# Will this change to a Trainium2 kernel pass its check?

The kernel runs 3 model parts in a row (whispe, codegen350, persimmon) on the 8 cores of one Trainium2 chip. It is written with Tile and Bass and kept as a source tree under src/, which a build step joins into one file. The check builds it, runs it in the instruction-level simulator with the race detector on, and compares the outputs with a reference. The source before the change passes.

## The change

~~~diff
--- a/src/codegen350/mlp.py
+++ b/src/codegen350/mlp.py
@@ -1,5 +1,5 @@
 from src.common.arena import Banks
-from src.common.env import ACT, BF16, F32, P, RANKS
+from src.common.env import ACT, ALU, BF16, F32, P, RANKS
 from src.common.hot import Hot, hidden_jobs
 from src.common.mlp import Partial, hidden, total
 from src.codegen350 import config as C
@@ -26,13 +26,10 @@
         st, x = self.st, self.env.exchange
         yield from self.sum.add([(st.w_o[:, 0, :], st.mix[:, _cols(self.b)])], False, True)
         x.scatter(x.inbox.parts[self.b][:], self.part[:].rearrange("p s f -> p (s f)"))
-def finish(env, st, y0, b, bank):
-    own = slice(b * C.BLOCK, (b + 1) * C.BLOCK)
+def finish(env, st, b, bank):
     ps = env.arena.bank(bank, [P, C.KT, C.BLOCK], F32, "c_sum")
-    total(env, ps[:], env.exchange.inbox.parts[b][:].rearrange("p r (k i) -> p r k i", i=C.BLOCK), env.consts.ident, [y0[:, :, own]])
-    for ct in range(C.KT):
-        env.bias.onto_features("c.b_down", ps[:, ct, :], ct, True)
-    env.nc.vector.tensor_copy(st.y1[:, :, own], ps[:])
+    total(env, ps[:], env.exchange.inbox.parts[b][:].rearrange("p r (k i) -> p r k i", i=C.BLOCK), env.consts.ident)
+    env.nc.vector.tensor_tensor(st.y1[:, :, b * C.BLOCK : (b + 1) * C.BLOCK], ps[:], st.resid[:, b, :, :], op=ALU.add)
 def rows_out(env, st, bank):
     nc, y1 = env.nc, env.exchange.inbox.y1
     ps = env.arena.bank(bank, [C.OWN, C.DIM], BF16, "c_rows")
--- a/src/codegen350/norm_in.py
+++ b/src/codegen350/norm_in.py
@@ -1,4 +1,4 @@
-from src.common.env import F32, P
+from src.common.env import ALU, F32, P
 from src.common.norms import norm_columns
 from src.codegen350 import config as C
 def norm_in(env, st, pool, y0, b, bank):
@@ -6,4 +6,6 @@
     sums = env.arena.bank(bank, [P, 2, C.BLOCK], F32, "c_ln")
     send = lambda _: env.exchange.gather(box.h[b][:].rearrange("p r k i -> p r (k i)"), st.h_own[:, b, :, :].rearrange("p k i -> p (k i)"))
     yield from norm_columns(env, pool, sums, {0: st.h_own[:, b, :, :]}, x, x, C.EPS, send)
+    bias = st.cols.col("b_down").unsqueeze(2).broadcast_to([P, C.KT, C.BLOCK])
+    env.nc.gpsimd.tensor_tensor(st.resid[:, b, :, :], x, bias, op=ALU.add)
 
--- a/src/codegen350/setup.py
+++ b/src/codegen350/setup.py
@@ -10,8 +10,7 @@
     st = State()
     w = lambda n: env.ins["codegen350_" + n]
     sec = env.stream.section("codegen_small")
-    st.rows, st.spans = load_rows(const, sec, {k: w(k) for k in ("g_a", "b_a", "b_up")}, "c", None)
-    env.bias.add_load(sec, "c.b_down", w("b_down"), None)
+    st.rows, st.spans = load_rows(const, sec, {k: w(k) for k in ("g_a", "b_a", "b_up", "b_down")}, "c", None)
     st.tables = {}
     for n in ("cos", "sin"):
         st.tables[n] = const.tile([P, C.TT, C.ROTATED // 2], BF16, name=f"{n}_rows")
@@ -61,6 +60,7 @@
 def place(env, st):
     a = env.arena
     st.h_own = a.place("c.h_own", [P, C.BLOCKS, C.KT, C.BLOCK], BF16)
+    st.resid = a.place("c.resid", [P, C.BLOCKS, C.KT, C.BLOCK], F32)
     st.k, st.mix = (a.place(f"c.{n}", [P, C.TOKENS], BF16) for n in ("k", "mix"))
     st.q = place_queries(env, "c", C.TOKENS)
     st.v = a.place("c.v", [P, C.TT, P], BF16)
--- a/src/common/arena.py
+++ b/src/common/arena.py
@@ -16,8 +16,8 @@
 _P_ACT = _row(_W1["w.w_o"][0], ("p.hid", 4096), ("p.xn_own", 512), ("p.twice", 1024))
 _IN = _row(_end(_W3), ("in.mix0", 1024), ("in.mix1", 512), *[(f"in.h{b}", 4096) for b in BLOCKS], *[(f"in.parts{b}", 4096) for b in BLOCKS], ("in.cols", 1024))
 _FRONT = _row(_end(_IN), *[(f"w.x{t}", 2048) for t in range(6)], ("w.q0", 1536), ("w.q1", 1536), ("w.k", 1536), ("w.v", 1536), ("w.h", 12288))
-_SOFT = _row(_end(_IN), *[(f"w.p{i}", 1536) for i in BLOCKS], *[(f"w.pt{i}", 1536) for i in BLOCKS])
-_C_ACT = _row(_end(_IN), ("c.h_own", 1024), ("c.q0", 1024), ("c.q1", 1024), ("c.k", 1024), ("c.v", 1024), ("c.mix", 1024), ("c.hid", 4096),
+_SOFT = _row(_end(_IN), *[(f"w.p{i}", 1536) for i in range(4)], *[(f"w.pt{i}", 1536) for i in BLOCKS])
+_C_ACT = _row(_end(_IN), ("c.h_own", 1024), ("c.resid", 2048), ("c.q0", 1024), ("c.q1", 1024), ("c.k", 1024), ("c.v", 1024), ("c.mix", 1024), ("c.hid", 4096),
               *[(f"c.p{i}", 1024) for i in range(2)], *[(f"c.pt{i}", 1024) for i in range(2)], ("c.y1", 1024))
 _TABLES = _row(_FRONT["w.h"][0], ("c.wide", 2048))
 _PART = _row(_FRONT["w.h"][0], ("part0", 4096), ("part1", 4096), ("w.rows", 2048), ("c.rows", 2048))
--- a/src/common/mlp.py
+++ b/src/common/mlp.py
@@ -34,8 +34,7 @@
             nc.scalar.copy(dst, src)
         else:
             nc.vector.tensor_copy(dst, src)
-def total(env, ps, parts, ident, more=(), start=True):
-    terms = [parts[:, r, :] for r in range(8)] + list(more)
-    for n, term in enumerate(terms):
-        env.nc.tensor.matmul(ps, ident[:], term, start=start and n == 0, stop=False, skip_group_check=True)
+def total(env, ps, parts, ident, start=True):
+    for r in range(8):
+        env.nc.tensor.matmul(ps, ident[:], parts[:, r], start=start and r == 0, stop=r == 7, skip_group_check=True)
 
--- a/src/common/softmax.py
+++ b/src/common/softmax.py
@@ -14,7 +14,7 @@
 class Pipeline:
     def __init__(self, env, pool, scores, turns, p, pt):
         self.env, self.pool = env, pool
-        self.scores, self.turns, self.p, self.pt = scores, turns, p, pt
+        self.scores, self.turns, self.p, self.pt, self.n = scores, turns, p, pt, 0
     def score(self, u):
         nc, c = self.env.nc, self.env.consts
         u.s = self.scores.take([P, u.keys], F32)
@@ -34,20 +34,24 @@
     def divide(self, u):
         nc = self.env.nc
         nc.vector.reciprocal(u.inv[:], u.total[:])
-        nc.vector.tensor_scalar(u.p[:], u.p[:], u.inv[:], None, op0=ALU.mult)
+        nc.gpsimd.tensor_scalar(u.p[:], u.p[:], u.inv[:], 1.0, op0=ALU.mult, op1=ALU.mult)
     def turn(self, u):
         nc = self.env.nc
         turned = self.turns.take([P, u.tiles, P], BF16)
         for rt in range(u.tiles):
             nc.tensor.transpose(turned[:, rt, :], u.p[:, rt * P : (rt + 1) * P], self.env.consts.ident[:])
         u.pt = self.pt.take([P, u.tiles, P], BF16)
-        nc.scalar.copy(u.pt[:], turned[:])
+        self.n += 1
+        if self.n % 2:
+            nc.scalar.copy(u.pt[:], turned[:])
+        else:
+            nc.vector.tensor_copy(u.pt[:], turned[:])
     def mix(self, u):
         for rt in range(u.tiles):
             self.env.nc.tensor.matmul(u.out()[u.e, :], u.v[:, rt, u.e], u.pt[:, rt, :], start=rt == 0, stop=rt == u.tiles - 1)
     def run(self, units, after, warm=None):
         n, late = len(units), []
-        for i in range(-2, n + 1):
+        for i in range(-2, n + 2):
             if i + 2 < n:
                 self.score(units[i + 2])
             if i < 1:
@@ -59,12 +63,12 @@
             for u in late:
                 after(u)
             late = []
-            if 0 <= i < n:
-                self.turn(units[i])
-            if 0 <= i - 1:
-                self.mix(units[i - 1])
-                late = [units[i - 1]]
-            if late and (late[0].urgent or i == n):
+            if 0 <= i - 1 < n:
+                self.turn(units[i - 1])
+            if 0 <= i - 2:
+                self.mix(units[i - 2])
+                late = [units[i - 2]]
+            if late and (late[0].urgent or i == n + 1):
                 after(late.pop())
             if i > 0:
                 self._warm(warm, i)
--- a/src/schedule.py
+++ b/src/schedule.py
@@ -71,14 +71,15 @@
     return att
 def whispe_attention(env, const, pool, w, c, p, att):
     fold = w_setup.fold(env, w, const)
-    play((att, 2), fold)
-    for _ in range(8):
+    play((att, 3))
+    for _ in range(5):
         play(att, fold)
+    play((att, 4))
     c_setup.widen(env, c)
     merge = w_merge.merge(env, w, pool, 0)
-    play(merge, (att, 2))
+    play(merge, (att, 2), (fold, 3))
     env.consts.warm(env, 8, 5)
-    drain(merge, att, fold)
+    drain(fold, merge, att)
     c_setup.turn(env, c, const)
     p_setup.turn(env, p, const)
     env.consts.table(env, ACT.Gelu_apprx_tanh)
@@ -123,7 +124,7 @@
     drain(queries)
     play((att, 3), add, att, add)
     drain(att)
-    c_mlp.finish(env, c, w.y0, 1, 2)
+    c_mlp.finish(env, c, 1, 2)
     p_setup.place(env, p)
     y1 = c.y1[:, :, 32:64]
     norm = p_norm.norm_in(env, p, pool, y1, 3)
@@ -143,7 +144,7 @@
     p_finish.take_residual(env, p)
     for half in range(2):
         p_mlp.down(env, p, 0, half)
-    c_mlp.finish(env, c, w.y0, 0, 6)
+    c_mlp.finish(env, c, 0, 6)
     c_mlp.rows_out(env, c, 7)
     finish = [p_finish.Finish(env, p, tt, 2 + tt) for tt in range(2)]
     p_mlp.down(env, p, 1, 0)
--- a/src/whispe/attention.py
+++ b/src/whispe/attention.py
@@ -4,7 +4,7 @@
 from src.whispe import config as C
 def attention(env, st, pool, order):
     a, nc, box = env.arena, env.nc, env.exchange.inbox
-    rings = (Ring(a, [f"w.{n}{i}" for i in range(3)]) for n in ("p", "pt"))
+    rings = (Ring(a, [f"w.{n}{i}" for i in range(k)]) for n, k in (("p", 4), ("pt", 3)))
     pipe = Pipeline(env, pool, Banks(a, (0, 2), "w_s"), Banks(a, (4,), "w_t"), *rings)
     units, banks, left = [], {}, [4, 2]
     for qt in order:
@@ -23,5 +23,5 @@
         left[g] -= 1
         if not left[g]:
             env.exchange.scatter(box.mix[g][:], st.mix[g][:].rearrange("p s i -> p (s i)"))
-    return pipe.run(units, after, {-1: 3, 0: 5, **{i: 1 for i in range(1, 12)}})
+    return pipe.run(units, after, {-1: 3, 0: 5, **{i: 1 for i in range(1, 13)}})
 
--- a/src/whispe/merge.py
+++ b/src/whispe/merge.py
@@ -1,4 +1,4 @@
-from src.common.env import ACT, BF16, F32, P
+from src.common.env import ACT, ALU, BF16, F32, P
 from src.common.norms import norm_columns
 from src.whispe import config as C
 def merge(env, st, pool, g):
@@ -23,5 +23,7 @@
     def sent(f):
         b = blocks[f]
         env.exchange.gather(box.h[b][:].rearrange("p r k i -> p r (k i)"), st.h2_own[b][:].rearrange("p k i -> p (k i)"))
+    bias = st.cols.col("b_down").unsqueeze(2).broadcast_to([P, C.KT, last - first])
     yield from norm_columns(env, pool, sums, outs, st.x1[:, :, own], near[:], C.EPS, sent, ACT.Gelu_apprx_tanh if g else ACT.Exp)
+    nc.gpsimd.tensor_tensor(st.x1[:, :, own], st.x1[:, :, own], bias, op=ALU.add)
 
--- a/src/whispe/mlp.py
+++ b/src/whispe/mlp.py
@@ -21,8 +21,6 @@
     own = slice(b * C.BLOCK, (b + 1) * C.BLOCK)
     ps = env.arena.bank(bank, [P, C.KT, C.BLOCK], F32, "w_sum")
     total(env, ps[:], env.exchange.inbox.parts[b][:].rearrange("p r (k i) -> p r k i", i=C.BLOCK), env.consts.ident)
-    for ct in range(C.KT):
-        env.bias.onto_features("w.b_down", ps[:, ct, :], ct, True)
     env.nc.vector.tensor_tensor(st.y0[:, :, own], ps[:], st.x1[:, :, own], op=ALU.add)
 def rows_out(env, st, bank):
     nc, y0 = env.nc, env.exchange.inbox.y0
--- a/src/whispe/norm_in.py
+++ b/src/whispe/norm_in.py
@@ -17,10 +17,11 @@
         nc.gpsimd.tensor_scalar(self.shift[:, one], self.mv[:, tt, 0:1], self.rstd[:, one], -1.0, op0=ALU.mult, op1=ALU.mult)
     def normalize(self, tt):
         nc, one, x = self.env.nc, slice(tt, tt + 1), self.st.x[tt]
-        if tt % 2:
-            nc.gpsimd.tensor_scalar(x[:], x[:], self.rstd[:, one], self.shift[:, one], op0=ALU.mult, op1=ALU.add)
+        if tt in (0, 2):
+            nc.scalar.activation(x[:], x[:], ACT.Identity, bias=self.shift[:, one], scale=self.rstd[:, one])
         else:
-            nc.scalar.activation(x[:], x[:], ACT.Identity, bias=self.shift[:, one], scale=self.rstd[:, one])
+            engine = nc.gpsimd if tt in (1, 3) else nc.vector
+            engine.tensor_scalar(x[:], x[:], self.rstd[:, one], self.shift[:, one], op0=ALU.mult, op1=ALU.add)
     def turn(self, third, warm=0):
         env, nc = self.env, self.env.nc
         self.turned = [self.banks.take([P, C.KT // 2, C.SPAN], BF16) for _ in range(2)]
@@ -33,5 +34,5 @@
         st = self.st
         for kt in range(C.KT):
             affine_columns(self.env, st.h[:, kt, third * C.SPAN : (third + 1) * C.SPAN], self.turned[kt % 2][:, kt // 2, :],
-                           st.gain[:, kt : kt + 1], st.bias[:, kt : kt + 1], "act" if kt % 2 else "dve")
+                           st.gain[:, kt : kt + 1], st.bias[:, kt : kt + 1], "act" if (kt % 4 == 3 if third == 2 else kt % 2) else "dve")
 
--- a/src/whispe/setup.py
+++ b/src/whispe/setup.py
@@ -21,9 +21,8 @@
         t = a.place(f"w.{n}", [P, C.KT, P], BF16)
         sec.add(t, t[:], w(n).rearrange("(p t) n -> p t n", t=C.KT))
         setattr(st, n, t)
-    st.rows, st.spans = load_rows(const, sec, {k: w(k) for k in ("b_q", "b_k", "b_v", "g_m", "b_m", "b_up")}, "w", nc.scalar)
-    for n in ("b_o", "b_down"):
-        env.bias.add_load(sec, f"w.{n}", w(n), None)
+    st.rows, st.spans = load_rows(const, sec, {k: w(k) for k in ("b_q", "b_k", "b_v", "g_m", "b_m", "b_up", "b_down")}, "w", nc.scalar)
+    env.bias.add_load(sec, "w.b_o", w("b_o"), None)
     st.own = a.place("w.own", [C.OWN, C.DIM], BF16)
     own = [bass.ds(env.rank * C.BLOCK + b * C.BLOCK * RANKS, C.BLOCK) for b in range(C.BLOCKS)]
     sec.group(st.own, [(st.own[b * C.BLOCK : (b + 1) * C.BLOCK, :], w("x")[own[b], :]) for b in range(C.BLOCKS)])
@@ -49,7 +48,7 @@
     st.b_up = const.tile([P, C.HT], F32, name="w_b_up")
     env.nc.vector.tensor_tensor(st.b_up[:], ps[:], st.cols.col("b_up"), op=ALU.add)
     yield
-    yield from fold_gain(env, st.w_up, st.cols.col("g_m"), "pool")
+    yield from fold_gain(env, st.w_up, st.cols.col("g_m"))
 def turn_gains(env, st, const):
     st.gain, st.bias = (const.tile([P, C.KT], F32, name=f"w_{n}_a32") for n in ("g", "b"))
     env.nc.vector.tensor_copy(st.gain[:], st.g_a[:])
~~~

## Review

The diff inserts c.resid and a fourth w.p slot into the rows of src/common/arena.py, which shifts later offsets. Which places share bytes with c.resid, w.p3, w.pt and the c tiles, and does place show a wait on the earlier tenant?

~~~text
$ cat -n src/common/arena.py | sed -n '1,80p'
1	from concourse import mybir
2	BANK, FLOAT32 = 2048, mybir.dt.float32
3	BLOCKS = range(3)
4	def _row(base, *items):
5	    out = {}
6	    for name, size in items:
7	        out[name] = (base, size)
8	        base += size
9	    return out
10	def _end(row):
11	    return max(a + n for a, n in row.values())
12	_W1 = _row(0, ("w.w_k", 2048), ("w.w_q", 2048), ("w.w_v", 2048), ("w.w_o", 16384), ("w.w_up", 8192), ("w.w_down", 8192))
13	_W2 = _row(_end(_W1), ("c.w_kqv", 6144), ("c.w_o", 2048), ("c.w_up", 8192), ("c.w_down", 8192))
14	_W3 = _row(_end(_W2), ("p.w_up", 32768), ("p.w_down", 32768))
15	_HID = _row(0, *[(f"w.hid{b}", 2048) for b in BLOCKS])
16	_P_ACT = _row(_W1["w.w_o"][0], ("p.hid", 4096), ("p.xn_own", 512), ("p.twice", 1024))
17	_IN = _row(_end(_W3), ("in.mix0", 1024), ("in.mix1", 512), *[(f"in.h{b}", 4096) for b in BLOCKS], *[(f"in.parts{b}", 4096) for b in BLOCKS], ("in.cols", 1024))
18	_FRONT = _row(_end(_IN), *[(f"w.x{t}", 2048) for t in range(6)], ("w.q0", 1536), ("w.q1", 1536), ("w.k", 1536), ("w.v", 1536), ("w.h", 12288))
19	_SOFT = _row(_end(_IN), *[(f"w.p{i}", 1536) for i in BLOCKS], *[(f"w.pt{i}", 1536) for i in BLOCKS])
20	_C_ACT = _row(_end(_IN), ("c.h_own", 1024), ("c.q0", 1024), ("c.q1", 1024), ("c.k", 1024), ("c.v", 1024), ("c.mix", 1024), ("c.hid", 4096),
21	              *[(f"c.p{i}", 1024) for i in range(2)], *[(f"c.pt{i}", 1024) for i in range(2)], ("c.y1", 1024))
22	_TABLES = _row(_FRONT["w.h"][0], ("c.wide", 2048))
23	_PART = _row(_FRONT["w.h"][0], ("part0", 4096), ("part1", 4096), ("w.rows", 2048), ("c.rows", 2048))
24	_P_PART = _row(_PART["part0"][0], ("part00", 2048), ("part01", 2048), ("part10", 2048), ("part11", 2048))
25	_BACK = _row(_end(_FRONT), ("w.mix0", 1024), ("w.mix1", 512), ("w.x1", 3072), *[(f"w.h2_own{b}", 512) for b in BLOCKS], ("w.y0", 1536), ("w.own", 2048))
26	_P_BACK = _row(_end(_FRONT), ("p.x_flat", 1024), ("p.y2", 1024), ("p.pos0", 1024), ("p.pos1", 1024))
27	PLAN = {**_W1, **_W2, **_W3, **_HID, **_P_ACT, **_IN, **_FRONT, **_SOFT, **_C_ACT, **_TABLES, **_PART, **_P_PART, **_BACK, **_P_BACK}
28	class Arena:
29	    def __init__(self, env, stack):
30	        self.sbuf = stack.enter_context(env.tc.tile_pool(name="arena", bufs=1))
31	        self.psum = stack.enter_context(env.tc.psum_pool(name="banks", bufs=1))
32	    def place(self, name, shape, dtype):
33	        at, size = PLAN[name]
34	        n = {"bfloat16": 2, "float32": 4}[dtype.name]
35	        for d in shape[1:]:
36	            n *= d
37	        assert n <= size, (name, n, size)
38	        return self.sbuf.tile(list(shape), dtype, name=name.replace(".", "_"), offset=at)
39	    def bank(self, first, shape, dtype, name):
40	        return self.psum.tile(list(shape), dtype, name=name, tag=f"bank{first}_{name}", offset=first * BANK)
41	class Banks:
42	    def __init__(self, arena, firsts, name):
43	        self.arena, self.firsts, self.name, self.n = arena, firsts, name, 0
44	    def next(self):
45	        return self.firsts[self.n % len(self.firsts)]
46	    def take(self, shape, dtype):
47	        first = self.next()
48	        self.n += 1
49	        return self.arena.bank(first, shape, dtype, self.name)
50	class Ring:
51	    def __init__(self, arena, names):
52	        self.arena, self.names, self.n = arena, names, 0
53	    def take(self, shape, dtype):
54	        self.n += 1
55	        return self.arena.place(self.names[(self.n - 1) % len(self.names)], shape, dtype)
~~~

From the end of _IN, the new rows give w.pt2 9216 to 10752, over w.x4 and w.x5; c.resid 1024 to 3072, over w.p0 and w.p1; c.y1 16384 to 17408, over w.k and w.v. Place allocates at an offset and shows no wait. From the schedule hunks: when are these tenants used last and replaced?

~~~text
$ cat -n src/schedule.py | sed -n '30,109p'
30	        w_setup.place_hidden(env, w)
31	        whispe_attention(env, const, pool, w, c, p, att)
32	        whispe_mlp(env, const, pool, w, c, p)
33	        down = codegen(env, const, pool, w, c, p)
34	        persimmon(env, w, c, p, down)
35	def part(env, n):
36	    return env.arena.place(f"part{n % 2}", [P, RANKS, 256], BF16)
37	def whispe_front(env, const, pool, w):
38	    norm, project, warm = w_norm.NormIn(env, w, pool), w_qkv.Project(env, w), env.consts.warm
39	    w_setup.turn_gains(env, w, const)
40	    norm.moments(0)
41	    norm.normalize(0)
42	    norm.moments(1)
43	    norm.normalize(1)
44	    for tt in (2, 3, 4):
45	        norm.moments(tt)
46	    norm.turn(0, 2)
47	    warm(env, 2)
48	    norm.affine(0)
49	    w_setup.turn(env, w, const)
50	    norm.normalize(2)
51	    norm.normalize(3)
52	    norm.moments(5)
53	    project.turned("k", 0)
54	    project.turned("q", 0)
55	    project.values(0)
56	    norm.turn(1, 2)
57	    norm.affine(1)
58	    norm.normalize(4)
59	    norm.normalize(5)
60	    project.turned("k", 1)
61	    project.turned("q", 1)
62	    project.values(1)
63	    norm.turn(2, 2)
64	    warm(env, 3)
65	    norm.affine(2)
66	    project.turned("k", 2)
67	    att = w_attention.attention(env, w, pool, (2, 3, 0, 1, 4, 5))
68	    play(att)
69	    project.values(2)
70	    project.turned("q", 2)
71	    return att
72	def whispe_attention(env, const, pool, w, c, p, att):
73	    fold = w_setup.fold(env, w, const)
74	    play((att, 2), fold)
75	    for _ in range(8):
76	        play(att, fold)
77	    c_setup.widen(env, c)
78	    merge = w_merge.merge(env, w, pool, 0)
79	    play(merge, (att, 2))
80	    env.consts.warm(env, 8, 5)
81	    drain(merge, att, fold)
82	    c_setup.turn(env, c, const)
83	    p_setup.turn(env, p, const)
84	    env.consts.table(env, ACT.Gelu_apprx_tanh)
85	    env.consts.warm(env, 3, 5)
86	def whispe_mlp(env, const, pool, w, c, p):
87	    p_setup.load(env, p, "w_up", env.consts.probe(env, env.exchange.inbox.h[1][:, 0, 0, :]))
88	    w_mlp.up_hot(env, w, 1)
89	    fold = c_setup.fold(env, c, const)
90	    for _ in w_mlp.up(env, w, 0):
91	        play((fold, 3))
92	    merge = w_merge.merge(env, w, pool, 1)
93	    play(merge)
94	    for b in (1, 0):
95	        for _ in w_mlp.down(env, w, b, part(env, 1 - b)):
96	            play((fold, 2), merge)
97	    drain(merge, fold)
98	    c_setup.place(env, c)
99	    up, p_fold = w_mlp.up(env, w, 2), p_setup.fold(env, p, const)
100	    play((p_fold, 2), (up, 4))
101	    w_mlp.finish(env, w, 1, 6)
102	    norm = {b: c_norm.norm_in(env, c, pool, w.y0, b, (4, 7)[b]) for b in (1, 0)}
103	    play((p_fold, 1), norm[1], (p_fold, 2), norm[1], p_fold)
104	    drain(norm[1])
105	    w_mlp.finish(env, w, 0, 5)
106	    play(norm[0], p_fold, norm[0], p_fold)
107	    drain(norm[0], p_fold, w_mlp.down(env, w, 2, part(env, 0)))
108	def codegen(env, const, pool, w, c, p):
109	    project = c_qkv.Project(env, c, pool)
~~~

The schedule lines show the drain of merge, att and fold at 81, merge for group 1 at 92 and c_setup.place at 98. The changed merge and fold use st.cols and fold_gain. From the src/whispe/setup.py hunks: where is cols created, from which rows, and which banks and weights does fold touch?

~~~text
$ cat -n src/whispe/setup.py | sed -n '1,75p'
1	from concourse import bass
2	from src.common.env import ALU, BF16, F32, P, RANKS
3	from src.common.fold import fold_bias, fold_gain
4	from src.common.softmax import place_queries
5	from src.common.vectors import load_rows, turn_rows
6	from src.whispe import config as C
7	class State:
8	    pass
9	def load(env, const):
10	    nc, a = env.nc, env.arena
11	    st = State()
12	    w = lambda n: env.ins["whispe_" + n]
13	    sec = env.stream.section("whispe")
14	    st.x = [a.place(f"w.x{tt}", [P, C.DIM], BF16) for tt in range(C.TT)]
15	    for tt in range(C.TT):
16	        sec.add(st.x[tt], st.x[tt][:], w("x")[tt * P : (tt + 1) * P, :])
17	    st.g_a, st.b_a = (const.tile([P, C.KT], BF16, name=f"w_{n}") for n in ("g_a", "b_a"))
18	    for n in ("g_a", "b_a"):
19	        sec.add(getattr(st, n), getattr(st, n)[:], w(n).rearrange("(p t) -> p t", t=C.KT), nc.scalar)
20	    for n in ("w_k", "w_q", "w_v"):
21	        t = a.place(f"w.{n}", [P, C.KT, P], BF16)
22	        sec.add(t, t[:], w(n).rearrange("(p t) n -> p t n", t=C.KT))
23	        setattr(st, n, t)
24	    st.rows, st.spans = load_rows(const, sec, {k: w(k) for k in ("b_q", "b_k", "b_v", "g_m", "b_m", "b_up")}, "w", nc.scalar)
25	    for n in ("b_o", "b_down"):
26	        env.bias.add_load(sec, f"w.{n}", w(n), None)
27	    st.own = a.place("w.own", [C.OWN, C.DIM], BF16)
28	    own = [bass.ds(env.rank * C.BLOCK + b * C.BLOCK * RANKS, C.BLOCK) for b in range(C.BLOCKS)]
29	    sec.group(st.own, [(st.own[b * C.BLOCK : (b + 1) * C.BLOCK, :], w("x")[own[b], :]) for b in range(C.BLOCKS)])
30	    for n, pieces in (("w_up", 2), ("w_o", 4), ("w_down", 2)):
31	        setattr(st, n, sec.weight(f"w.{n}", w(n), pieces))
32	    sec.issue()
33	    return st
34	def place(env, st):
35	    a, blocks = env.arena, range(C.BLOCKS)
36	    st.h = a.place("w.h", [P, C.KT, C.TOKENS], BF16)
37	    st.k = a.place("w.k", [P, C.TOKENS], BF16)
38	    st.q = place_queries(env, "w", C.TOKENS)
39	    st.v = a.place("w.v", [P, C.TT, P], BF16)
40	    st.mix = [a.place(f"w.mix{g}", [P, RANKS, b - a0], BF16) for g, (a0, b) in enumerate(C.GROUPS)]
41	    st.x1 = a.place("w.x1", [P, C.KT, C.OWN], F32)
42	    st.h2_own = [a.place(f"w.h2_own{b}", [P, C.KT, C.BLOCK], BF16) for b in blocks]
43	    st.y0 = a.place("w.y0", [P, C.KT, C.OWN], BF16)
44	def place_hidden(env, st):
45	    st.hid = [env.arena.place(f"w.hid{b}", [P, C.HT, C.SPAN], BF16) for b in range(C.BLOCKS)]
46	def fold(env, st, const):
47	    ps = env.arena.bank(7, [P, C.HT], F32, "fold")
48	    yield from fold_bias(env, ps, st.w_up, st.cols.exact("b_m"))
49	    st.b_up = const.tile([P, C.HT], F32, name="w_b_up")
50	    env.nc.vector.tensor_tensor(st.b_up[:], ps[:], st.cols.col("b_up"), op=ALU.add)
51	    yield
52	    yield from fold_gain(env, st.w_up, st.cols.col("g_m"), "pool")
53	def turn_gains(env, st, const):
54	    st.gain, st.bias = (const.tile([P, C.KT], F32, name=f"w_{n}_a32") for n in ("g", "b"))
55	    env.nc.vector.tensor_copy(st.gain[:], st.g_a[:])
56	    env.nc.vector.tensor_copy(st.bias[:], st.b_a[:])
57	def turn(env, st, const):
58	    st.cols = turn_rows(env, const, env.arena.bank(7, [P, 128], BF16, "cols"), st.rows, st.spans, "w")
59	    st.b_q = const.tile([P, 1], F32, name="w_b_q")
60	    env.nc.vector.tensor_scalar(st.b_q[:], st.cols.col("b_q"), C.SCALE, None, op0=ALU.mult)
~~~

The arena and schedule lines leave open what merge does across its steps. From the src/whispe/merge.py hunk: which banks, which mix inbox and which st.x1 columns does merge use, and what reads x1 before the added bias?

~~~text
$ cat -n src/whispe/merge.py | sed -n '1,29p'
1	from src.common.env import ACT, BF16, F32, P
2	from src.common.norms import norm_columns
3	from src.whispe import config as C
4	def merge(env, st, pool, g):
5	    nc, box = env.nc, env.exchange.inbox
6	    first, last = C.GROUPS[g]
7	    own = slice(first, last)
8	    y = env.arena.bank(7, [P, C.KT, last - first], F32, "w_y")
9	    for ct in range(C.KT):
10	        nc.tensor.matmul(y[:, ct, :], st.own[:, ct * P : (ct + 1) * P], env.consts.ident[: C.OWN, own], start=ct == 0, stop=False, skip_group_check=True)
11	    for ct in range(C.KT):
12	        env.bias.onto_features("w.b_o", y[:, ct, :], ct, False)
13	    yield
14	    for ct in range(C.KT):
15	        for r in range(C.KT):
16	            nc.tensor.matmul(y[:, ct, :], st.w_o[:, r, ct * P : (ct + 1) * P], box.mix[g][:, r, :], start=False, stop=r == C.KT - 1, skip_group_check=True)
17	    near = pool.tile([P, C.KT, last - first], BF16, name="x1_near", bufs=1)
18	    nc.vector.tensor_copy(near[:], y[:])
19	    nc.scalar.copy(st.x1[:, :, own], y[:])
20	    sums = env.arena.bank(5, [P, 2, last - first], F32, "w_ln")
21	    blocks = {f - first: f // C.BLOCK for f in range(first, last, C.BLOCK)}
22	    outs = {f: st.h2_own[b][:] for f, b in reversed(blocks.items())}
23	    def sent(f):
24	        b = blocks[f]
25	        env.exchange.gather(box.h[b][:].rearrange("p r k i -> p r (k i)"), st.h2_own[b][:].rearrange("p k i -> p (k i)"))
26	    yield from norm_columns(env, pool, sums, outs, st.x1[:, :, own], near[:], C.EPS, sent, ACT.Gelu_apprx_tanh if g else ACT.Exp)
~~~

The lines answer both: fold and merge each take bank 7, and cols is made by turn. Open hazards: fold's bank 7 tile still in use when merge takes it, arena overlaps, x1 order, rows capacity, softmax banks. The changed schedule gives fold five steps before merge. Where are fold_bias, fold_gain, and play defined?

~~~text
$ grep -rnE 'def (fold_bias|fold_gain|play|drain|turn_rows|load_rows|affine_columns|norm_columns|onto_features|add_load)|bank\(7|total\(' src
src/common/mlp.py:37:def total(env, ps, parts, ident, more=(), start=True):
src/common/order.py:1:def play(*line):
src/common/order.py:9:def drain(*stages):
src/common/vectors.py:11:def load_rows(pool, section, vectors, name, queue):
src/common/vectors.py:21:def turn_rows(env, pool, bank, rows, spans, name):
src/common/vectors.py:31:    def add_load(self, section, name, ap, queue):
src/common/vectors.py:34:    def onto_features(self, name, ps, t, stop):
src/common/fold.py:2:def fold_bias(env, ps, w, bias):
src/common/fold.py:8:def fold_gain(env, w, gain, engine="dve"):
src/common/norms.py:11:def affine_columns(env, out, turned, gain, bias, engine):
src/common/norms.py:16:def norm_columns(env, pool, sums, outs, x, x_bf16, eps, sent, then=ACT.Gelu_apprx_tanh):
src/whispe/mlp.py:23:    total(env, ps[:], env.exchange.inbox.parts[b][:].rearrange("p r (k i) -> p r k i", i=C.BLOCK), env.consts.ident)
src/whispe/setup.py:47:    ps = env.arena.bank(7, [P, C.HT], F32, "fold")
src/whispe/setup.py:58:    st.cols = turn_rows(env, const, env.arena.bank(7, [P, 128], BF16, "cols"), st.rows, st.spans, "w")
src/whispe/merge.py:8:    y = env.arena.bank(7, [P, C.KT, last - first], F32, "w_y")
src/persimmon/finish.py:22:        total(env, self.ps[:, cols], half_of(box.parts[1 + tt], half), env.consts.ident, start=False)
src/codegen350/mlp.py:32:    total(env, ps[:], env.exchange.inbox.parts[b][:].rearrange("p r (k i) -> p r k i", i=C.BLOCK), env.consts.ident, [y0[:, :, own]])
~~~

The grep placed fold_bias and fold_gain at src/common/fold.py lines 2 and 8, play and drain in src/common/order.py. Fold and merge both name bank 7. How often does fold_bias yield, and where does it last write the bank 7 tile?

~~~text
$ cat -n src/common/fold.py | sed -n '1,25p'
1	from src.common.env import ALU, P
2	def fold_bias(env, ps, w, bias):
3	    k_tiles = w.shape[1]
4	    for t in range(w.shape[2] // P):
5	        for kt in range(k_tiles):
6	            env.nc.tensor.matmul(ps[:, t : t + 1], w[:, kt, t * P : (t + 1) * P], bias[:, kt : kt + 1], start=kt == 0, stop=kt == k_tiles - 1)
7	        yield
8	def fold_gain(env, w, gain, engine="dve"):
9	    for kt in range(w.shape[1]):
10	        if engine == "pool":
11	            env.nc.gpsimd.tensor_scalar(w[:, kt, :], w[:, kt, :], gain[:, kt : kt + 1], 1.0, op0=ALU.mult, op1=ALU.mult)
12	        else:
13	            env.nc.vector.tensor_scalar(w[:, kt, :], w[:, kt, :], gain[:, kt : kt + 1], None, op0=ALU.mult)
14	        yield
15	def scale_high(env, w, gain):
16	    half = w.shape[1] // 2
17	    for kt in range(half, 2 * half):
18	        env.nc.gpsimd.tensor_scalar(w[:, kt, :], w[:, kt, :], gain[:, kt : kt + 1], 1.0, op0=ALU.mult, op1=ALU.mult)
19	        yield
20	def add_high(env, w, gain):
21	    half = w.shape[1] // 2
22	    for kt in range(half):
23	        env.nc.vector.scalar_tensor_tensor(w[:, kt, :], w[:, kt, :], gain[:, kt : kt + 1], w[:, kt + half, :], op0=ALU.mult, op1=ALU.add)
24	        yield
~~~

The grep placed play at line 1 and drain at line 9 of src/common/order.py. The bank 7 question needs the exact step order. What does play do with a generator and with a pair such as (att, 3), and how does drain order its stages?

~~~text
$ cat -n src/common/order.py | sed -n '1,20p'
1	def play(*line):
2	    for item in line:
3	        stage, n = item if isinstance(item, tuple) else (item, 1)
4	        for _ in range(n):
5	            if hasattr(stage, "__next__"):
6	                next(stage, None)
7	            else:
8	                stage()
9	def drain(*stages):
10	    for stage in stages:
11	        for _ in stage:
12	            pass
13	def chain(*stages):
14	    for stage in stages:
15	        if hasattr(stage, "__next__"):
16	            yield from stage
17	        else:
18	            made = stage()
19	            if hasattr(made, "__next__"):
20	                yield from made
~~~

Fold_bias yields once per column block and then fold adds b_up and yields. Play takes the pair's count; drain finishes stages in order, so fold now ends before merge. From the src/common/softmax.py hunks: how many steps has run, and at which step is each slot taken and each after call made?

~~~text
$ cat -n src/common/softmax.py | sed -n '1,80p'
1	from src.common.env import ACT, ALU, AXIS, BF16, F32, P
2	CHUNK = 512
3	def place_queries(env, layer, tokens):
4	    out = []
5	    for h in range(2):
6	        out.append(env.arena.place(f"{layer}.q{h}", [P, tokens], BF16))
7	        env.nc.gpsimd.memset(out[h][(1 - h) * P // 2 : (2 - h) * P // 2, :], 0.0)
8	    return out
9	class Unit:
10	    def __init__(self, q, k, v, head, head_dim, qt, keys, causal, out, urgent=False):
11	        self.q, self.k, self.v, self.qt, self.keys, self.causal, self.out, self.urgent = q, k, v, qt, keys, causal, out, urgent
12	        self.e = slice(head * head_dim, (head + 1) * head_dim)
13	        self.tiles = keys // P
14	class Pipeline:
15	    def __init__(self, env, pool, scores, turns, p, pt):
16	        self.env, self.pool = env, pool
17	        self.scores, self.turns, self.p, self.pt = scores, turns, p, pt
18	    def score(self, u):
19	        nc, c = self.env.nc, self.env.consts
20	        u.s = self.scores.take([P, u.keys], F32)
21	        for a in range(0, u.keys, CHUNK):
22	            z = min(u.keys, a + CHUNK)
23	            last = u.causal and z == u.keys
24	            nc.tensor.matmul(u.s[:, a:z], u.q[:, u.qt * P : (u.qt + 1) * P], u.k[:, a:z], start=True, stop=not last, skip_group_check=u.causal)
25	        if u.causal:
26	            nc.tensor.matmul(u.s[:, u.keys - P :], c.ident[:], c.mask[:], start=False, stop=True, skip_group_check=True)
27	    def exp(self, u):
28	        nc = self.env.nc
29	        low, total, inv = (self.pool.tile([P, 1], F32, name=f"sm_{n}", bufs=3) for n in ("low", "sum", "inv"))
30	        nc.vector.reduce_max(low[:], u.s[:], axis=AXIS.X, negate=True)
31	        u.p = self.p.take([P, u.keys], BF16)
32	        nc.scalar.activation(u.p[:], u.s[:], ACT.Exp, bias=low[:], accum_out=total[:])
33	        u.total, u.inv = total, inv
34	    def divide(self, u):
35	        nc = self.env.nc
36	        nc.vector.reciprocal(u.inv[:], u.total[:])
37	        nc.vector.tensor_scalar(u.p[:], u.p[:], u.inv[:], None, op0=ALU.mult)
38	    def turn(self, u):
39	        nc = self.env.nc
40	        turned = self.turns.take([P, u.tiles, P], BF16)
41	        for rt in range(u.tiles):
42	            nc.tensor.transpose(turned[:, rt, :], u.p[:, rt * P : (rt + 1) * P], self.env.consts.ident[:])
43	        u.pt = self.pt.take([P, u.tiles, P], BF16)
44	        nc.scalar.copy(u.pt[:], turned[:])
45	    def mix(self, u):
46	        for rt in range(u.tiles):
47	            self.env.nc.tensor.matmul(u.out()[u.e, :], u.v[:, rt, u.e], u.pt[:, rt, :], start=rt == 0, stop=rt == u.tiles - 1)
48	    def run(self, units, after, warm=None):
49	        n, late = len(units), []
50	        for i in range(-2, n + 1):
51	            if i + 2 < n:
52	                self.score(units[i + 2])
53	            if i < 1:
54	                self._warm(warm, i)
55	            if 0 <= i + 1 < n:
56	                self.exp(units[i + 1])
57	            if 0 <= i < n:
58	                self.divide(units[i])
59	            for u in late:
60	                after(u)
61	            late = []
62	            if 0 <= i < n:
63	                self.turn(units[i])
64	            if 0 <= i - 1:
65	                self.mix(units[i - 1])
66	                late = [units[i - 1]]
67	            if late and (late[0].urgent or i == n):
68	                after(late.pop())
69	            if i > 0:
70	                self._warm(warm, i)
71	            yield i
72	    def _warm(self, warm, i):
73	        self.env.consts.warm(self.env, (warm or {}).get(i, 0), self.turns.next())
~~~

The order lines fix the step counts before merge. From the src/whispe/attention.py hunk: which banks hold the scores, turned and mixed tiles, how many units are there, which are urgent, and when does the group 0 scatter leave?

~~~text
$ cat -n src/whispe/attention.py | sed -n '1,28p'
1	from src.common.arena import Banks, Ring
2	from src.common.env import ALU, F32, P
3	from src.common.softmax import Pipeline, Unit
4	from src.whispe import config as C
5	def attention(env, st, pool, order):
6	    a, nc, box = env.arena, env.nc, env.exchange.inbox
7	    rings = (Ring(a, [f"w.{n}{i}" for i in range(3)]) for n in ("p", "pt"))
8	    pipe = Pipeline(env, pool, Banks(a, (0, 2), "w_s"), Banks(a, (4,), "w_t"), *rings)
9	    units, banks, left = [], {}, [4, 2]
10	    for qt in order:
11	        for h in range(C.HEADS_HERE):
12	            units.append(Unit(st.q[h], st.k, st.v, h, C.HEAD_DIM, qt, C.TOKENS, False, lambda qt=qt: mixed(qt), h and qt in (order[3], order[-1])))
13	    def mixed(qt):
14	        if qt not in banks:
15	            banks[qt] = a.bank(6, [P, P], F32, "w_m")
16	        return banks[qt]
17	    def after(u):
18	        if u.e.start == 0:
19	            return
20	        g, b, first = u.qt // 4, u.qt // 2 % 2, u.qt % 2 * 4
21	        out, src = st.mix[g][:, first : first + 4, b * C.BLOCK : (b + 1) * C.BLOCK], mixed(u.qt)[:].rearrange("p (s i) -> p s i", s=4)
22	        nc.vector.tensor_scalar(out, src, st.cols.col("b_v"), None, op0=ALU.add)
23	        left[g] -= 1
24	        if not left[g]:
25	            env.exchange.scatter(box.mix[g][:], st.mix[g][:].rearrange("p s i -> p (s i)"))
26	    return pipe.run(units, after, {-1: 3, 0: 5, **{i: 1 for i in range(1, 12)}})
~~~

Those lines show sixteen steps in the new run, with score, exp and divide unchanged in time and turn and mix one step later. Single-bank mixed tiles are still read before the next mix. The rows hazard stays: how many rows fit, how is b_down laid out, and what type does col return?

~~~text
$ cat -n src/common/vectors.py | sed -n '1,60p'
1	from src.common.env import BF16, F32, P
2	class Columns:
3	    def __init__(self, tile, exact, spans):
4	        self.tile, self.bf16, self.spans = tile, exact, spans
5	    def col(self, name, t=None):
6	        a, b = self.spans[name]
7	        return self.tile[:, a:b] if t is None else self.tile[:, a + t : a + t + 1]
8	    def exact(self, name):
9	        a, b = self.spans[name]
10	        return self.bf16[:, a:b]
11	def load_rows(pool, section, vectors, name, queue):
12	    spans, at = {}, 0
13	    for key, ap in vectors.items():
14	        n = ap.shape[0] // P
15	        spans[key] = (at, at + n)
16	        at += n
17	    assert at <= P, (name, at)
18	    rows = pool.tile([at, P], BF16, name=f"{name}_rows")
19	    section.group(rows, [(rows[spans[k][0] : spans[k][1], :], ap.rearrange("(n p) -> n p", p=P)) for k, ap in vectors.items()], queue)
20	    return rows, spans
21	def turn_rows(env, pool, bank, rows, spans, name):
22	    at = rows.shape[0]
23	    env.nc.tensor.transpose(bank[:, :at], rows[:], env.consts.ident[:at, :at])
24	    tile, exact = (pool.tile([P, at], d, name=f"{name}_cols{d.name}") for d in (F32, BF16))
25	    env.nc.vector.tensor_copy(tile[:], bank[:, :at])
26	    env.nc.vector.tensor_copy(exact[:], bank[:, :at])
27	    return Columns(tile, exact, spans)
28	class BiasRows:
29	    def __init__(self, env, pool, width):
30	        self.env, self.tile, self.at = env, pool.tile([97, width], BF16, name="bias_rows"), {}
31	    def add_load(self, section, name, ap, queue):
32	        at = self.at[name] = 32 * len(self.at), ap.shape[0]
33	        section.group(self.tile, [(self.tile[at[0] : at[0] + 1, : at[1]], ap.rearrange("(o n) -> o n", o=1))], queue)
34	    def onto_features(self, name, ps, t, stop):
35	        at, _ = self.at[name]
36	        ones = self.env.consts.ones[at : at + 1, : ps.shape[1]]
37	        self.env.nc.tensor.matmul(ps, self.tile[at : at + 1, t * P : (t + 1) * P], ones, start=False, stop=stop, skip_group_check=True)
38	    def onto_tokens(self, name, ps, stop):
39	        at, n = self.at[name]
40	        self.env.nc.tensor.matmul(ps, self.env.consts.ones[at : at + 1, :], self.tile[at : at + 1, :n], start=False, stop=stop, skip_group_check=True)
~~~

Those attention lines show twelve units, if there are two heads, and a scatter of group 0 after its fourth tile. Both merge and norm_in now add a bias behind norm_columns. From those calls: where does norm_columns yield, who reads x, and on which engine?

~~~text
$ cat -n src/common/norms.py | sed -n '1,60p'
1	from src.common.env import ACT, ALU, BF16, F32, P
2	CHUNK = 512
3	def row_moments(env, pool, mv, x):
4	    nc = env.nc
5	    rows, cols = x.shape
6	    n = cols // CHUNK
7	    stats = pool.tile([rows, n, nc.vector.BN_STATS_DIM], F32, name="ln_stats")
8	    for c in range(n):
9	        nc.vector.bn_stats(stats[:, c, :], x[:, c * CHUNK : (c + 1) * CHUNK])
10	    nc.vector.bn_aggr(mv, stats[:])
11	def affine_columns(env, out, turned, gain, bias, engine):
12	    if engine == "act":
13	        env.nc.scalar.activation(out, turned, ACT.Identity, bias=bias, scale=gain)
14	    else:
15	        env.nc.vector.tensor_scalar(out, turned, gain, bias, op0=ALU.mult, op1=ALU.add)
16	def norm_columns(env, pool, sums, outs, x, x_bf16, eps, sent, then=ACT.Gelu_apprx_tanh):
17	    nc = env.nc
18	    _, tiles, n = x.shape
19	    dim = tiles * P
20	    wide = [P, tiles, n]
21	    env.consts.table(env, ACT.Sqrt)
22	    for t in range(tiles):
23	        nc.tensor.matmul(sums[:, 0, :], env.consts.ones[:], x_bf16[:, t, :], start=t == 0, stop=t == tiles - 1)
24	    yield
25	    c = pool.tile(wide, F32, name="lc_c", bufs=1)
26	    nc.vector.scalar_tensor_tensor(c[:], sums[:, 0, :].unsqueeze(1).broadcast_to(wide), -1.0 / dim, x, op0=ALU.mult, op1=ALU.add)
27	    sq = pool.tile(wide, BF16, name="lc_sq", bufs=1)
28	    nc.vector.tensor_tensor(sq[:], c[:], c[:], op=ALU.mult)
29	    for t in range(tiles):
30	        nc.tensor.matmul(sums[:, 1, :], env.consts.ones[:], sq[:, t, :], start=t == 0, stop=t == tiles - 1)
31	    yield
32	    std, scale = (pool.tile([P, n], F32, name=f"lc_{k}", bufs=1) for k in ("std", "scale"))
33	    nc.scalar.activation(std[:], sums[:, 1, :], ACT.Sqrt, bias=eps_tile(env, pool, eps), scale=1.0 / dim)
34	    env.consts.table(env, then)
35	    nc.vector.reciprocal(scale[:], std[:])
36	    for first, out in outs.items():
37	        part = slice(first, first + out.shape[2])
38	        nc.vector.tensor_tensor(out, c[:, :, part], scale[:, part].unsqueeze(1).broadcast_to(list(out.shape)), op=ALU.mult)
39	        sent(first)
40	def eps_tile(env, pool, eps):
41	    if not hasattr(env.consts, "eps"):
42	        env.consts.eps = {}
43	    if eps not in env.consts.eps:
44	        tile = env.consts.pool.tile([P, 1], F32, name="eps")
45	        env.nc.gpsimd.memset(tile[:], eps)
46	        env.consts.eps[eps] = tile
47	    return env.consts.eps[eps][:]
~~~

The vectors lines show up to 128 rows, feature t*P+p, and an F32 copy behind col. Norms lines: norm_columns yields twice and sends before returning. An open hazard is a blocked gpsimd queue, because divides and bias adds now sit there. Which lines of src/common put waits, semaphores or transfers on gpsimd?

~~~text
$ grep -rnE 'gpsimd|wait|sem|critical|def (scatter|gather|group|issue|probe|warm)' src/common
src/common/stream.py:7:        self.ring = [env.tc.alloc_semaphore(f"stream{i}") for i in range(RING)]
src/common/stream.py:22:    def group(self, tile, pairs, queue=None):
src/common/stream.py:30:    def issue(self, depth=None, behind=None):
src/common/stream.py:32:        with s.env.tc.tile_critical(name=f"stream_{self.name}", done=done):
src/common/stream.py:40:                (sem,) = s.take(1)
src/common/stream.py:42:                    queue.dma_start(out, src).then_inc(sem, 16)
src/common/stream.py:43:                done[(sem, 16 * len(pairs))] = [tile]
src/common/stream.py:44:    def _paced(self, sems, done):
src/common/stream.py:45:        n, depth = 0, len(sems)
src/common/stream.py:49:                sem, turn = sems[n % depth], n // depth
src/common/stream.py:51:                    queue.wait_ge(sem, 16 * turn)
src/common/stream.py:52:                queue.dma_start(out, src).then_inc(sem, 16)
src/common/stream.py:56:                done.setdefault((sems[k], value), []).append(tile)
src/common/hot.py:7:        self.filled = env.tc.alloc_semaphore(f"{name}_filled")
src/common/hot.py:8:        self.freed = [env.tc.alloc_semaphore(f"{name}_freed{n}") for n in range(len(self.kinds))]
src/common/hot.py:15:        with self.env.tc.tile_critical(name=f"hot_{self.name}", done=done):
src/common/hot.py:18:                    nc.tensor.wait_ge(*self._freed(n - len(self.banks)))
src/common/hot.py:24:                engine.wait_ge(self.filled, n + 1)
src/common/hot.py:26:                    engine.wait_ge(second.passed, n - 1)
src/common/hot.py:27:                sem, value = self._freed(n)
src/common/hot.py:28:                evacuate(engine, ps).then_inc(sem, 1)
src/common/hot.py:30:                    second.engine.wait_ge(sem, value)
src/common/hot.py:33:            for sem, value in {self._freed(n)[0]: self._freed(n)[1] for n in range(len(jobs))}.items():
src/common/hot.py:34:                done[(sem, value)] = [*written, *self.banks]
src/common/hot.py:40:        self.passed = env.tc.alloc_semaphore(f"{name}_passed")
src/common/consts.py:19:    def warm(self, env, n, bank=7):
src/common/consts.py:25:    def probe(self, env, ap, bank=7):
src/common/fold.py:11:            env.nc.gpsimd.tensor_scalar(w[:, kt, :], w[:, kt, :], gain[:, kt : kt + 1], 1.0, op0=ALU.mult, op1=ALU.mult)
src/common/fold.py:18:        env.nc.gpsimd.tensor_scalar(w[:, kt, :], w[:, kt, :], gain[:, kt : kt + 1], 1.0, op0=ALU.mult, op1=ALU.mult)
src/common/exchange.py:17:    def __init__(self, env, stack, sems):
src/common/exchange.py:19:        self.cc = stack.enter_context(env.tc.collective(replica_groups=GROUPS, shared_outs=[t[:] for t in self.inbox.all()], sems=sems))
src/common/exchange.py:22:        return self.cc.sems[self.used - 1]
src/common/exchange.py:23:    def gather(self, every, mine):
src/common/exchange.py:25:        inc = self.cc.remote_dma_broadcast_einops(every, mine, remote_sem=slot, repeat="R p f -> S p R f")
src/common/exchange.py:26:        self.cc.wait_inc(slot, inc, acquire=[every])
src/common/exchange.py:27:    def scatter(self, every, mine):
src/common/exchange.py:29:        inc = self.cc.remote_dma_broadcast_einops(every, mine, remote_sem=slot, rearrange="R p (S f) -> S p R f")
src/common/exchange.py:30:        self.cc.wait_inc(slot, inc, acquire=[every])
src/common/exchange.py:32:        sem = self._slot()
src/common/exchange.py:37:            self.cc.remote_dma(slot_of(rank), mine, remote_sem=sem, pid=to.pnc, routing_id=to.rid, dma_engine_mask=get_dma_mask_from_physical(me, zero))
(45 lines in all)
~~~

The grep put no explicit wait on gpsimd by name; it showed waits through queue and engine variables in src/common/stream.py and hot.py, and wait_inc in exchange.py, whose engine these lines do not show. The gpsimd blocking and the stream semaphore reuse thus stay partly open. Are the arena, bank 7, step order and bias layout hazards closed?

## Verdict

1. The change delays turn and mix, moves divides and bias adds to gpsimd, adds c.resid and a fourth w.p slot, and reorders fold, merge and attention.
2. Arena: from the end of _IN, _SOFT ends at 7*1536 = 10752 and _C_ACT at 17408, both below w.h at 18432. w.pt2 now also covers w.x5; whispe_front issues the last norm.turn before play(att). src/schedule.py:98 places the c tiles after attention is drained.
3. Bank 7: w.hid gives 2048/(2*256) = 4 column blocks if SPAN is 256, so fold_bias yields 4 times and the fifth step emits the b_up add, the last use of fold's bank. Merge takes the bank after exactly five steps. This is the heaviest risk and it comes out safe.
4. Exchange order: unit 7 is mixed at i = 9, the twelfth step. Merge starts after 1+3+5+4 = 13, so the group 0 scatter is issued before merge reads mix0.
5. Rings, in whispe: exp, divide and turn keep three units live in four slots. Two pt tiles are live in three slots. In bank 6, after(u) precedes the next tile's mix.
6. Bias: rows use (n p), so column t holds feature t*P+p, as onto_features did; col is F32. norm_columns reads x before the add, and finish later reads x1 in whispe and resid in codegen350.
7. Open: the engine of wait_inc, the reuse of stream semaphores after two fewer groups, and the room for slightly wider cols tiles. Each likely holds.

Forecast: passes.

## The check

~~~text
tile_stack_whispe_codegen350_persimmon.py: 33 modules, 1277 lines
Relative error of output 0 in the simulator: 3.471e-03
Relative error of output 1 in the simulator: 5.095e-03
Relative error of output 2 in the simulator: 5.961e-03
1 passed
~~~

## What the pass rests on

The check passed, so the listed hazards did not fire, but a pass does not name the reason. The bank 7 handover from fold to merge, decided by the five fold steps in src/schedule.py, is the candidate. How do the docs describe a new tile that takes a slot whose older tile is still used later?

~~~text
$ grep -rnE '[Dd]eadlock|waiting for tile slot|slot.*releas|releas.*slot' docs
(library or docs, not printed)
~~~

The candidate rests on how a slot is handed on, which the docs may state. Where do the fold and att lines stand in src/schedule.py as it now is?

~~~text
$ grep -rnE 'range\(5\)|play\(att, fold\)|play\(\(att, [0-9]\)|play\(merge|C.HT|"fold"' src/schedule.py
74:    play((att, 3))
75:    for _ in range(5):
76:        play(att, fold)
77:    play((att, 4))
80:    play(merge, (att, 2), (fold, 3))
94:    play(merge)
125:    play((att, 3), add, att, add)
~~~

The docs grep pointed to line 206 of the Tile page (02-tile.md), on manual schedules: where an engine keeps the written order, an instruction whose pool slot is freed only by a later instruction of that same engine ends the build in a deadlock. The second grep showed lines 75 and 77. If the loop gives fold three steps, with attention's count kept, does the build still order bank 7?

The safety rests on the five fold steps before merge. Four emit the matmuls into fold's bank 7 tile and the fifth emits the b_up add that reads it; only then does merge place its y tile in bank 7. With three steps, merge's first matmuls wait on the tensor engine for that tile's last use, while fold's fourth matmul block stands behind them on the same engine. The build should find this cycle. Attention still has 3+3+6 = 12 steps in these lines, so nothing else moves.

~~~diff
--- a/src/schedule.py
+++ b/src/schedule.py
@@ -72,9 +72,9 @@
 def whispe_attention(env, const, pool, w, c, p, att):
     fold = w_setup.fold(env, w, const)
     play((att, 3))
-    for _ in range(5):
+    for _ in range(3):
         play(att, fold)
-    play((att, 4))
+    play((att, 6))
     c_setup.widen(env, c)
     merge = w_merge.merge(env, w, pool, 0)
     play(merge, (att, 2), (fold, 3))
~~~

A deadlock at the build is likely: Tile's scheduler should report a tile slot or release wait at bank 7, between merge's w_y tile and the fold tile, and the eight cores should never run.

~~~text
tile_stack_whispe_codegen350_persimmon.py: 33 modules, 1277 lines
E   concourse.bass_interp.DeadlockException: Deadlock detected!
E   Tile w_y_935 (needed by I-936, InstMatmult from src/whispe/merge.py:10) is waiting for a slot of tag 'bank7_w_y' of pool 'banks' (bufs=1); live tiles on the bytes of that tag's free slots: fold_668.
E   If tiles on the same bytes must be live at the same time, give one of them other bytes, for example with offset= or a larger ring window.
Core 0 deadlocked waiting for tile slot w_y_935 (space=PSUM, bytes=262144, tag=Some("bank7_w_y_banks_105")) in I-936
(cores stuck: [0]; every core's waits and its program are in check.log)
1 failed
~~~

## Why

In src/schedule.py the changed kernel steps fold five times before merge. With the four column blocks inferred in the verdict, the first four steps write fold's bank 7 tile, and the fifth, in src/whispe/setup.py, issues the b_up add that reads it. Merge then places w_y in bank 7. With three fold steps and attention's twelve kept, fold's fourth block and the add came behind merge's first matmuls, and the build stopped in Tile's scheduler: w_y_935, needed at src/whispe/merge.py:10, waited while fold_668 was live on those bytes. The runs do not separate four steps from five, nor isolate arena offsets, rings, bias layout or exchange order.

To carry away: here the check passed with fold's last use of bank 7 written before merge's first matmul, and the build failed with that use written after it.

Read before the verdict: src/common/arena.py:1-80, src/schedule.py:30-109, src/whispe/setup.py:1-75, src/whispe/merge.py:1-29, src/common/fold.py:1-25, src/common/order.py:1-20, src/common/softmax.py:1-80, src/whispe/attention.py:1-28, src/common/vectors.py:1-60, src/common/norms.py:1-60.
